# Will this change to a Trainium2 kernel pass its check?

The kernel runs 3 model parts in a row (w2v, aftf, olmo1) on the 8 cores of one Trainium2 chip. It is written with Tile and Bass and kept as a source tree under src/, which a build step joins into one file. The check builds it, runs it in the instruction-level simulator with the race detector on, and compares the outputs with a reference. The source before the change passes.

## The change

~~~diff
--- a/src/aftf/enter.py
+++ b/src/aftf/enter.py
@@ -6,7 +6,7 @@
     nc, a = K.nc, K.A
     sc = a["stg2"][0:64, 0, :]
     with section(K, "enter_aftf") as s:
-        ready = norms.mean_var(s, nc, sc, norms.stats(s, nc, x, sc))
+        ready = norms.mean_var(s, nc, sc)
         s.dve.wait(norms.rstd(s, nc, sc, EPS, a["power"][0:64, 0:1], ready))
         s.dve.tick(norms.normalize(nc, a["zg2"][:, :], x[:, :], sc))
         s.pool.tick(nc.gpsimd.tensor_tensor(out=a["xC"][:, :], in0=x[:, :], in1=a["bo2"][:, :], op=ALU.add))
--- a/src/aftf/groups.py
+++ b/src/aftf/groups.py
@@ -1,10 +1,10 @@
 from types import SimpleNamespace
 from src.aftf.config import BA, BM, BUP, EPS, GA, GM, MINE
-ENTER = SimpleNamespace(T=MINE, at=0, z="zg2", h="x1_s", vec="vec2", gain=GA, bias=BA, bank=0)
+ENTER = SimpleNamespace(T=MINE, at=0, z="zg2", h="x1_s", vec="vec2", gain=GA, bias=BA, bank=4)
 PROJECT = SimpleNamespace(T=MINE, mix="mix2_d", w="wo2", x="xC", z="zg2", scratch="stg2", row=1, eps=EPS, after="bd2", bank=0)
 def stripe(h):
     return SimpleNamespace(
-        T=32, at=32 * h, z="zg2", h=f"h2_s{h}", vec="vec2", gain=GM, bias=BM, bank=2 * h, hd=f"h2_d{h}", wup="wup2", hid=f"hid2_{h}", bup=BUP,
+        T=32, at=32 * h, z="zg2", h=f"h2_s{h}", vec="vec2", gain=GM, bias=BM, bank=4 - 4 * h, hd=f"h2_d{h}", wup="wup2", hid=f"hid2_{h}", bup=BUP,
         wdn="wdn2", ps=f"p2_{h}_s", pd=f"p2_{h}_d", x="xC", y="y2",
     )
 STRIPES = (stripe(0), stripe(1))
--- a/src/aftf/near.py
+++ b/src/aftf/near.py
@@ -3,26 +3,30 @@
 def columns(r):
     start = (0, 512, 896, 1152)[r]
     return slice(start, start + 512 - 128 * r)
-def run(K):
+def weigh(K):
     nc, a = K.nc, K.A
-    pos, nearT, m = a["pos"], a["nearT"], a["negmax"]
+    pos, m = a["pos"], a["negmax"]
     with section(K, "near") as s:
-        masked, emptied = [], []
         for t in range(4):
-            top = s.dve.tick(nc.vector.tensor_reduce(out=m[:, t : t + 1], in_=pos[:, t, :], axis=AX.X, op=ALU.max, negate=True))
-            s.act.wait(top)
+            s.act.wait(s.dve.tick(nc.vector.tensor_reduce(out=m[:, t : t + 1], in_=pos[:, t, :], axis=AX.X, op=ALU.max, negate=True)))
             ready = s.act.tick(nc.scalar.activation(out=pos[:, t, :], in_=pos[:, t, :], func=ACTF.Exp, bias=m[:, t : t + 1], scale=1.0))
             diag = pos[:, t, 128 * t : 128 * t + 128]
             s.pool.wait(ready)
-            masked.append(s.pool.tick(nc.gpsimd.affine_select(out=diag, in_=diag, pattern=[[-1, 128]], compare_op=ALU.is_ge, fill=0.0, base=0, channel_multiplier=1)))
+            s.pool.tick(nc.gpsimd.affine_select(out=diag, in_=diag, pattern=[[-1, 128]], compare_op=ALU.is_ge, fill=0.0, base=0, channel_multiplier=1))
+        s.last(s.act, m)
+        s.last(s.pool, pos)
+def flip(K):
+    nc, a = K.nc, K.A
+    pos, nearT = a["pos"], a["nearT"]
+    with section(K, "near_flip") as s:
+        emptied = []
         for r in range(4):
-            ps = a.half(4 + r % 2)
-            s.pe.wait(*masked, *emptied[r - 2 : r - 1])
+            ps = a.half(6 + r % 2)
+            s.pe.wait(*emptied[r - 2 : r - 1])
             for t in range(r, 4):
                 step = nc.tensor.transpose(ps[:, 128 * t : 128 * t + 128], pos[:, t, 128 * r : 128 * r + 128], a["ident"][:, :])
             s.dve.wait(s.pe.tick(step))
             emptied.append(s.dve.tick(nc.vector.tensor_copy(nearT[:, columns(r)], ps[:, 128 * r : 512])))
         s.last(s.pe, pos, a["ident"])
-        s.last(s.act, m)
-        s.last(s.dve, nearT, a.pair[2])
+        s.last(s.dve, nearT, a.pair[3])
 
--- a/src/common/consts.py
+++ b/src/common/consts.py
@@ -3,14 +3,16 @@
 PLAN = {
     "ident": (203 * KB, (128, 128), BF16, 0, 17),
     "power": (203 * KB + 256, (128, 8), F32, 0, 17),
+    "warm": (203 * KB + 288, (128, 8), F32, 0, 0),
     "ones": (204 * KB, (1, 512), BF16, 0, 17),
     "ident_f": (64 * KB + 512, (128, 128), F32, 0, 0),
 }
 def make(K):
+    K.nc.gpsimd.memset(K.A["power"][:, :], -0.5)
+    K.nc.scalar.copy(K.A["warm"][:, :], K.A["power"][:, :])
     nc, f, b = K.nc, K.A["ident_f"], K.A["ident"]
     nc.gpsimd.memset(f[:, :], 0.0)
     nc.gpsimd.affine_select(out=f[:, :], in_=f[:, :], pattern=[[-1, 128]], compare_op=ALU.not_equal, fill=1.0, base=0, channel_multiplier=1)
     nc.gpsimd.tensor_copy(b[:, :], f[:, :])
-    nc.gpsimd.memset(K.A["power"][:, :], -0.5)
     nc.gpsimd.memset(K.A["ones"][:, :], 1.0)
 
--- a/src/common/context.py
+++ b/src/common/context.py
@@ -13,9 +13,10 @@
     round: Any = None
     rank: Any = None
     def __post_init__(self):
-        self.rank = self.tc.nc.sync.partition_id()
         self.stream = Stream(self.tc)
         self.sems = [self.tc.alloc_semaphore("steps_" + e) for e in ENGINES]
+    def read_rank(self):
+        self.rank = self.nc.sync.partition_id()
     @property
     def nc(self):
         return self.tc.nc
--- a/src/common/finish.py
+++ b/src/common/finish.py
@@ -1,17 +1,21 @@
 from src.common.section import section
 from src.common.types import ALU
-def run(K, p):
+def run(K, p, stats=None):
     nc, a, T = K.nc, K.A, p.T
     x, y, rows = a[p.x], a[p.y], slice(p.at, p.at + T)
-    with section(K, "finish_" + p.y) as s:
+    with section(K, f"finish_{p.y}{p.at}") as s:
         for half in range(2):
-            ps, cols = a.bank(p.bank + half), slice(512 * half, 512 * half + 512)
+            ps, cols = a.bank(2 * half), slice(512 * half, 512 * half + 512)
             pd = a[f"{p.pd}{half}"]
             for j in range(4):
                 for r in range(8):
                     mm = nc.tensor.matmul(ps[rows, 128 * j : 128 * j + 128], lhsT=pd[:, r, T * j : T * j + T], rhs=a["ident"][:, :], start=r == 0, stop=r == 7)
             s.dve.wait(s.pe.tick(mm))
-            s.dve.tick(nc.vector.tensor_tensor(out=y[rows, cols], in0=x[rows, cols], in1=ps[rows, :], op=ALU.add))
+            done = s.dve.tick(nc.vector.tensor_tensor(out=y[rows, cols], in0=x[rows, cols], in1=ps[rows, :], op=ALU.add))
+            if stats:
+                s.dve.wait(done)
+                s.dve.tick(nc.vector.bn_stats(out=a[stats[0]][rows, stats[1], 2 + 6 * half : 8 + 6 * half], in_=y[rows, cols]))
+                s.last(s.dve, a[stats[0]])
             s.last(s.pe, pd, a["ident"])
-        s.last(s.dve, x, y, a.pair[p.bank // 2])
+        s.last(s.dve, x, y, a.pair[0], a.pair[1])
 
--- a/src/common/norms.py
+++ b/src/common/norms.py
@@ -2,13 +2,14 @@
 def stats(s, nc, x, sc):
     nc.vector.bn_stats(out=sc[:, 2:8], in_=x[:, 0:512])
     return s.dve.tick(nc.vector.bn_stats(out=sc[:, 8:14], in_=x[:, 512:1024]))
-def mean_var(s, nc, sc, ready):
-    s.dve.wait(ready)
+def mean_var(s, nc, sc, *ready):
+    s.dve.wait(*ready)
     return s.dve.tick(nc.vector.bn_aggr(out=sc[:, 0:2], in_=sc[:, 2:14].rearrange("p (a b) -> p a b", a=2)))
 def rstd(s, nc, sc, eps, power, ready):
+    v = sc[:, :, 1] if len(sc.shape) == 3 else sc[:, 1:2]
     s.pool.wait(ready)
-    s.pool.wait(s.pool.tick(nc.gpsimd.tensor_scalar(out=sc[:, 1:2], in0=sc[:, 1:2], scalar1=float(eps), scalar2=None, op0=ALU.add)))
-    return s.pool.tick(nc.gpsimd.tensor_tensor(out=sc[:, 1:2], in0=sc[:, 1:2], in1=power, op=ALU.pow))
+    s.pool.wait(s.pool.tick(nc.gpsimd.tensor_scalar(out=v, in0=v, scalar1=float(eps), scalar2=None, op0=ALU.add)))
+    return s.pool.tick(nc.gpsimd.tensor_tensor(out=v, in0=v, in1=power, op=ALU.pow))
 def shift(s, nc, sc, ready):
     s.pool.wait(ready)
     return s.pool.tick(nc.gpsimd.tensor_scalar(out=sc[:, 14:15], in0=sc[:, 0:1], scalar1=sc[:, 1:2], scalar2=-1.0, op0=ALU.mult, op1=ALU.mult))
--- a/src/common/project.py
+++ b/src/common/project.py
@@ -8,15 +8,15 @@
         for half in range(2):
             for r in range(8):
                 cols = slice(512 * half, 512 * half + 512)
-                mm = nc.tensor.matmul(a.bank(p.bank + half)[0:T, :], lhsT=mix[:, r, :], rhs=w[:, r, cols], start=r == 0, stop=r == 7)
-            s.pe.tick(mm)
-        s.last(s.pe, mix, w, a.pair[p.bank // 2])
+                mm = nc.tensor.matmul(a.bank(2 * half)[0:T, :], lhsT=mix[:, r, :], rhs=w[:, r, cols], start=r == 0, stop=r == 7)
+            s.free(s.pe.tick(mm), a.pair[half])
+        s.last(s.pe, mix, w)
 def norm(K, p):
     nc, a, T = K.nc, K.A, p.T
     x, z, sc = a[p.x], a[p.z], a[p.scratch][0:T, p.row, :]
     with section(K, "norm_" + p.x) as s:
         for half in range(2):
-            ps, cols = a.bank(p.bank + half), slice(512 * half, 512 * half + 512)
+            ps, cols = a.bank(2 * half), slice(512 * half, 512 * half + 512)
             s.dve.wait(s.dve.tick(nc.vector.tensor_tensor(out=x[:, cols], in0=x[:, cols], in1=ps[0:T, :], op=ALU.add)))
             ready = s.dve.tick(nc.vector.bn_stats(out=sc[:, 2 + 6 * half : 8 + 6 * half], in_=x[:, cols]))
         ready = norms.rstd(s, nc, sc, p.eps, a["power"][0:T, 0:1], norms.mean_var(s, nc, sc, ready))
@@ -24,14 +24,14 @@
         ready = s.dve.tick(norms.normalize(nc, z[0:T, :], x[:, :], sc))
         s.pool.wait(ready)
         s.pool.tick(nc.gpsimd.tensor_tensor(out=x[:, :], in0=x[:, :], in1=a[p.after][0:T, :], op=ALU.add))
-        s.last(s.dve, z, a.pair[p.bank // 2])
+        s.last(s.dve, z, a.pair[0], a.pair[1])
         s.last(s.pool, x, a[p.scratch], a["power"], a[p.after])
 def columns(K, p):
     nc, a, T = K.nc, K.A, p.T
     z, h, vec = a[p.z], a[p.h], a[p.vec]
     with section(K, "columns_" + p.h) as s:
         for half, clock in enumerate((s.dve, s.act)):
-            ps = a.half(p.bank + 2 + half)
+            ps = a.half(p.bank + half)
             for k in range(4):
                 x = z[p.at : p.at + T, :].rearrange("p (f k) -> p f k", k=8)[:, :, 4 * half + k]
                 step = nc.tensor.transpose(ps[:, T * k : T * k + T], x, a["ident"][p.at : p.at + T, p.at : p.at + T])
@@ -45,6 +45,6 @@
                 else:
                     step = nc.vector.tensor_scalar(out=out, in0=in_, scalar1=g, scalar2=b, op0=ALU.mult, op1=ALU.add)
             clock.tick(step)
-            s.last(clock, h, vec, a.pair[p.bank // 2 + 1])
+            s.last(clock, h, vec, a.pair[p.bank // 2])
         s.last(s.pe, z, a["ident"])
 
--- a/src/olmo1/enter.py
+++ b/src/olmo1/enter.py
@@ -6,27 +6,31 @@
     nc, a = K.nc, K.A
     sc, z, x = a["stg2"][0:32, 2, :], a["zg2"], y[0:32, :]
     with section(K, "enter_olmo1") as s:
-        ready = norms.mean_var(s, nc, sc, norms.stats(s, nc, x, sc))
+        ready = norms.mean_var(s, nc, sc)
         s.dve.wait(norms.rstd(s, nc, sc, EPS, a["power"][0:32, 0:1], ready))
         s.dve.tick(norms.normalize(nc, z[0:32, :], x, sc))
         s.last(s.dve, y, z, a["stg2"])
         s.last(s.pool, a["power"])
 def columns(K):
     nc, a = K.nc, K.A
-    z, z3, vec, ps = a["zg2"], a["z3_s"], a["vec3"], a.half(2)
+    z, z3, vec = a["zg2"], a["z3_s"], a["vec3"]
+    x = z[0:32, :].rearrange("p (f k) -> p f k", k=8)
     with section(K, "columns_olmo1") as s:
-        for k in range(8):
-            x = z[0:32, :].rearrange("p (f k) -> p f k", k=8)[:, :, k]
-            step = nc.tensor.transpose(ps[:, 32 * k : 32 * k + 32], x, a["ident"][0:32, 0:32])
-        s.dve.wait(s.pe.tick(step))
-        for c in range(16):
-            src = ps[:, 32 * (c % 8) : 32 * (c % 8) + 32]
-            step = nc.vector.tensor_scalar(out=z3[:, c, :], in0=src, scalar1=vec[:, c : c + 1], scalar2=None, op0=ALU.mult)
-        s.dve.tick(step)
+        for half, clock in enumerate((s.dve, s.act)):
+            ps = a.half(4 + half)
+            for k in range(4):
+                step = nc.tensor.transpose(ps[:, 32 * k : 32 * k + 32], x[:, :, 4 * half + k], a["ident"][0:32, 0:32])
+            clock.wait(s.pe.tick(step))
+            for k in range(8):
+                c, src = 8 * (k // 4) + 4 * half + k % 4, ps[:, 32 * (k % 4) : 32 * (k % 4) + 32]
+                if half:
+                    step = nc.scalar.mul(z3[:, c, :], src, vec[:, c : c + 1])
+                else:
+                    step = nc.vector.tensor_scalar(out=z3[:, c, :], in0=src, scalar1=vec[:, c : c + 1], scalar2=None, op0=ALU.mult)
+            s.free(clock.tick(step), z3, a.pair[2], vec)
         for h in range(2):
             step = nc.vector.tensor_copy(a["y2c"][:, 4 * h : 4 * h + 4, :].rearrange("p s n -> p (s n)"), a["y2"][0:32, :])
         s.dve.tick(step)
         s.last(s.pe, z, a["ident"])
-        s.last(s.dve, vec, a["y2"], a["y2c"])
-        s.free((s.dve, 1), z3, a.pair[1])
+        s.last(s.dve, a["y2"], a["y2c"])
 
--- a/src/schedule.py
+++ b/src/schedule.py
@@ -24,17 +24,20 @@
     a, load_ = K.A, K.stream.issue
     A, B, (C, D), P = GROUP["A"], GROUP["B"], aftf_groups.STRIPES, aftf_groups.PROJECT
     load_(K, "first", load.first(K))
-    load.vectors(K)
-    load_(K, "heads", load.heads(K) + aftf_load.positions(K) + load.kept(K))
+    K.read_rank()
+    load.norm_vectors(K)
     consts.make(K)
+    load_(K, "heads", load.entered(K) + load.heads(K) + aftf_load.positions(K) + load.kept(K))
+    load.other_vectors(K)
     with exchange.round_of(K, 6, "h0_1", "mixA_d", "mixB_d", "hA_d", "pA_d0", "pA_d1"):
         load.cast(K, 0, 16)
         w2v_enter.run(K)
         gather(K, "h0_1", "h0_s")
         load.biases(K)
         load.cast(K, 16, 39)
+        near.weigh(K)
         qkv.run(K, 0)
-        near.run(K)
+        near.flip(K)
         load.residual(K)
         qkv.run(K, 1, load.second(K) + aftf_load.early(K))
         aftf_load.vectors(K)
@@ -48,17 +51,17 @@
         project.norm(K, A)
         project.columns(K, A)
         gather(K, "hA_d", "hA_s")
-        attend.steps(K, both, 6)
+        attend.steps(K, both, 4)
         mlp.run(K, A, range(4), loads=olmo1_load.gate_up(K, 0) + olmo1_load.gate_up(K, 1))
         mlp.run(K, A, downs=range(4), beside=both)
+        scatter(K, "pA_d0", "pA_s0")
+        mlp.run(K, A, downs=range(4, 8), beside=both)
+        scatter(K, "pA_d1", "pA_s1")
         scatter(K, "mixB_d", "mixB_s")
-        scatter(K, "pA_d0", "pA_s0")
-        mlp.run(K, A, downs=range(4, 8))
-        scatter(K, "pA_d1", "pA_s1")
         aftf_load.cast(K)
         olmo1_load.cast(K)
     with exchange.round_of(K, 6, "x1_d", "hB_d", "mix2_d", "h2_d0", "h2_d1", "y0_root"):
-        finish.run(K, A)
+        finish.run(K, A, ("stg2", 0))
         enter.run(K, a["yA"])
         project.matmuls(K, B)
         project.columns(K, aftf_groups.ENTER)
@@ -84,7 +87,7 @@
         mlp.run(K, C, downs=range(4, 8))
         scatter(K, "p2_0_d1", "p2_0_s1")
         mlp.run(K, D, range(4))
-        finish.run(K, C)
+        finish.run(K, C, ("stg2", 2))
         olmo1_enter.run(K, a["y2"])
         mlp.run(K, B, downs=(4, 5))
         olmo1_enter.columns(K)
@@ -95,6 +98,7 @@
         for name in ("pB_{}0", "pB_{}1", "p2_1_{}0", "p2_1_{}1"):
             scatter(K, name.format("d"), name.format("s"))
         gateup.quarter(K, 0, olmo1_load.gate_up(K, 2) + olmo1_load.gate_up(K, 3))
+        gateup.quarter(K, 1)
         finish.run(K, B)
         finish.run(K, D)
     with exchange.round_of(K, 9, "y0_root", "y1_root", "res3", "hid3_d0", "hid3_d1", "hid3_d2", "hid3_d3", "y2_root0", "y2_root1"):
@@ -102,12 +106,11 @@
         down.selector(K)
         load_(K, "olmo1_4", olmo1_load.down(K, 2) + olmo1_load.down(K, 3))
         for q in range(4):
-            if q:
+            if q > 1:
                 gateup.quarter(K, q)
             gather(K, f"hid3_d{q}", f"hid3_s{q}")
-            if q == 1:
-                stores.send_stripes(K, a["y0_root"], w2v.B.stripes, a["yB"])
-                stores.send_stripes(K, a["y1_root"], ((0, 1), (256, 1)), a["y2"])
+        stores.send_stripes(K, a["y0_root"], w2v.B.stripes, a["yB"])
+        stores.send_stripes(K, a["y1_root"], ((0, 1), (256, 1)), a["y2"])
         stores.store(K, 0, a["y0_root"])
         stores.store(K, 1, a["y1_root"])
         for i in range(2):
--- a/src/w2v/enter.py
+++ b/src/w2v/enter.py
@@ -5,27 +5,50 @@
 from src.w2v.load import BA, GA
 TILES, ROWS = 5, 80
 def run(K):
-    nc, a = K.nc, K.A
+    nc, a, st = K.nc, K.A, K.A["st1"]
     with section(K, "enter_w2v") as s:
-        seen = [stats(K, s, t) for t in range(2)]
-        rows = norms.stats(s, nc, a["xe1"], a["st1"][0:ROWS, TILES, :])
-        z = [normalize(K, s, t, seen[t]) for t in range(2)]
-        seen.append(stats(K, s, 2))
-        row_columns(K, s, rows, lambda: seen.append(stats(K, s, 3)))
-        seen.append(stats(K, s, 4))
-        z += [normalize(K, s, t, seen[t]) for t in range(2, TILES)]
-        flip(K, s, z)
+        first = std(K, s, 0, 3, [stats(K, s, t) for t in range(3)][-1])
+        more = [stats(K, s, t) for t in (3, 4)][-1]
+        for t in (0, 1, 2):
+            flip(K, s, t, normalize(K, s, t, first))
+        second = std(K, s, 3, 5, more)
+        rows = norms.stats(s, nc, a["xe1"], st[0:ROWS, TILES, :])
+        for t in (3, 4):
+            flip(K, s, t, normalize(K, s, t, second))
+        sc = st[0:ROWS, TILES, :]
+        ready = norms.rstd(s, nc, sc, EPS, a["power"][0:ROWS, 0:1], norms.mean_var(s, nc, sc, rows))
+        full = s.pe.n
+        for k in range(8):
+            empty(K, s, (s.act, s.dve)[k % 2], a["h0_0"][:, k, :], a.half(k)[:, 0:BLOCK], k, (s.pe, full))
+        s.dve.wait(ready)
+        s.pe.wait(s.dve.tick(norms.normalize(nc, a["xe1"][:, :], a["xe1"][:, :], sc)))
+        row_columns(K, s)
         s.last(s.pe, a["ident"], a["xe1"], *(a[f"xt{t}"] for t in range(TILES)))
-        s.last(s.pool, a["st1"], a["power"])
+        s.last(s.pool, st, a["power"])
         for e in (s.act, s.dve):
-            s.last(e, a["h0_0"], a["h0_s"], a["vec1"], a["st1"], a.pair[0], a.pair[1])
+            s.last(e, a["h0_0"], a["h0_s"], a["vec1"], st, *a.pair)
 def stats(K, s, t):
     return norms.stats(s, K.nc, K.A[f"xt{t}"], K.A["st1"][:, t, :])
+def std(K, s, t0, t1, ready):
+    nc, st = K.nc, K.A["st1"]
+    for t in range(t0, t1):
+        ready = norms.mean_var(s, nc, st[:, t, :], ready)
+    ready = norms.rstd(s, nc, st[:, t0:t1, :], EPS, K.A["power"][:, 0 : t1 - t0], ready)
+    odd = t0 + 1 - t0 % 2
+    return norms.shift(s, nc, st[:, odd, :], ready)
 def normalize(K, s, t, ready):
     nc, x, sc = K.nc, K.A[f"xt{t}"][:, :], K.A["st1"][:, t, :]
-    ready = norms.rstd(s, nc, sc, EPS, K.A["power"][:, 0:1], norms.mean_var(s, nc, sc, ready))
-    s.act.wait(norms.shift(s, nc, sc, ready))
+    if t % 2 == 0:
+        s.dve.wait(ready)
+        return s.dve.tick(norms.normalize(nc, x, x, sc))
+    s.act.wait(ready)
     return s.act.tick(nc.scalar.activation(out=x, in_=x, func=ACTF.Identity, bias=sc[:, 14:15], scale=sc[:, 1:2]))
+def flip(K, s, t, ready):
+    nc, x = K.nc, K.A[f"xt{t}"][:, :].rearrange("p (f k) -> p f k", k=8)
+    s.pe.wait(ready)
+    for k in range(8):
+        step = nc.tensor.transpose(K.A.half(k)[:, 128 * t : 128 * t + 128], x[:, :, k], K.A["ident"][:, :])
+    return s.pe.tick(step)
 def empty(K, s, clock, out, in_, k, full):
     nc, vec = K.nc, K.A["vec1"]
     g, b = vec[:, GA + k : GA + k + 1], vec[:, BA + k : BA + k + 1]
@@ -33,29 +56,15 @@
     if clock is s.act:
         return s.act.tick(nc.scalar.activation(out=out, in_=in_, func=ACTF.Identity, bias=b, scale=g))
     return s.dve.tick(nc.vector.tensor_scalar(out=out, in0=in_, scalar1=g, scalar2=b, op0=ALU.mult, op1=ALU.add))
-def row_columns(K, s, ready, between):
-    nc, a, sc = K.nc, K.A, K.A["st1"][0:ROWS, TILES, :]
-    x = a["xe1"]
-    ready = norms.rstd(s, nc, sc, EPS, a["power"][0:ROWS, 0:1], norms.mean_var(s, nc, sc, ready))
-    s.dve.wait(ready)
-    s.pe.wait(s.dve.tick(norms.normalize(nc, x[:, :], x[:, :], sc)))
-    between()
+def row_columns(K, s):
+    nc, a = K.nc, K.A
+    x = a["xe1"][:, :].rearrange("p (f k) -> p f k", k=8)
+    s.pe.wait((s.act, s.act.n), (s.dve, s.dve.n - 1))
     for half, clock in enumerate((s.act, s.dve)):
-        ps = a.half(2 + half)
+        ps = a.half(6 + half)
         for k in range(4):
-            c = x[:, :].rearrange("p (f k) -> p f k", k=8)[:, :, 4 * half + k]
-            step = nc.tensor.transpose(ps[:, ROWS * k : ROWS * k + ROWS], c, a["ident"][0:ROWS, 0:ROWS])
+            step = nc.tensor.transpose(ps[:, ROWS * k : ROWS * k + ROWS], x[:, :, 4 * half + k], a["ident"][0:ROWS, 0:ROWS])
         full = s.pe.tick(step)
         for k in range(4):
             empty(K, s, clock, a["h0_s"][:, 4 * half + k, :], ps[:, ROWS * k : ROWS * k + ROWS], 4 * half + k, full)
-def flip(K, s, z):
-    nc, a, emptied = K.nc, K.A, []
-    s.pe.wait(*z)
-    for k in range(8):
-        ps = a.half(k % 2)[:, 0:BLOCK]
-        s.pe.wait(*emptied[k - 2 : k - 1])
-        for t in range(TILES):
-            x = a[f"xt{t}"][:, :].rearrange("p (f k) -> p f k", k=8)[:, :, k]
-            step = nc.tensor.transpose(ps[:, 128 * t : 128 * t + 128], x, a["ident"][:, :])
-        emptied.append(empty(K, s, (s.act, s.dve)[k % 2], a["h0_0"][:, k, :], ps, k, s.pe.tick(step)))
 
--- a/src/w2v/groups.py
+++ b/src/w2v/groups.py
@@ -7,5 +7,5 @@
         T=g.mine, mix=f"mix{n}_d", w="wo1", x="x" + n, z="zg", h=f"h{n}_s", scratch="stg1", row="AB".index(n), vec="vec1", gain=GM, bias=BM, eps=EPS,
         after="bd1", bank=bank, hd=f"h{n}_d", wup="wup1", hid="hid" + n, bup=BUP, wdn="wdn1", ps=f"p{n}_s", pd=f"p{n}_d", y="y" + n, at=0,
     )
-GROUP = {"A": names(A, 0), "B": names(B, 0)}
+GROUP = {"A": names(A, 4), "B": names(B, 4)}
 
--- a/src/w2v/load.py
+++ b/src/w2v/load.py
@@ -4,10 +4,11 @@
 from src.w2v.config import A, B, rows
 GA, BA, BQ, BK, BV, GM, BM, BUP = 0, 8, 16, 17, 18, 19, 27, 35
 def first(K):
-    x, xe, xt = K.ins["w2v_x"], K.A["xe1"], [K.A[f"xt{t}"] for t in range(5)]
-    tiles = [(xt[t], xt[t][:, :], x[128 * t : 128 * t + 128, :]) for t in range(5)]
-    rest = [(xe, xe[0:64, :], x[bass.ds(K.rank * 64 + 640, 64), :]), (xe, xe[64:80, :], x[bass.ds(K.rank * 16 + 1152, 16), :])]
-    return tiles[:2] + rest + tiles[2:]
+    x, xt = K.ins["w2v_x"], [K.A[f"xt{t}"] for t in range(5)]
+    return [(xt[t], xt[t][:, :], x[128 * t : 128 * t + 128, :]) for t in range(5)]
+def entered(K):
+    x, xe = K.ins["w2v_x"], K.A["xe1"]
+    return [(xe, xe[0:64, :], x[bass.ds(K.rank * 64 + 640, 64), :]), (xe, xe[64:80, :], x[bass.ds(K.rank * 16 + 1152, 16), :])]
 def kept(K):
     out = []
     for g in (A, B):
@@ -19,11 +20,15 @@
     return [folded(K, f"w{n}1", "w2v_w_" + n) for n in "vkq"]
 def second(K):
     return [blocked(K, "wo1", "w2v_w_o"), folded(K, "wup1", "w2v_w_up"), blocked(K, "wdn1", "w2v_w_down")]
-def vectors(K):
+def norm_vectors(K):
+    vectors(K, (("g_a", GA, 8), ("b_a", BA, 8)))
+def other_vectors(K):
     nc, i, s = K.nc, K.ins, K.A["vec1_b"]
-    for name, c, n in (("g_a", GA, 8), ("b_a", BA, 8), ("b_v", BV, 1), ("b_k", BK, 1), ("b_q", BQ, 1), ("g_m", GM, 8), ("b_m", BM, 8)):
-        nc.scalar.dma_start(out=s[:, c : c + n], in_=i["w2v_" + name][:].rearrange("(p k) -> p k", k=n))
+    vectors(K, (("b_v", BV, 1), ("b_k", BK, 1), ("b_q", BQ, 1), ("g_m", GM, 8), ("b_m", BM, 8)))
     nc.scalar.dma_start(out=s[:, BUP : BUP + 4], in_=i["w2v_b_up"][:].rearrange("(j p) -> p j", p=128), allow_slow_non_contiguous=True)
+def vectors(K, names):
+    for name, c, n in names:
+        K.nc.scalar.dma_start(out=K.A["vec1_b"][:, c : c + n], in_=K.ins["w2v_" + name][:].rearrange("(p k) -> p k", k=n))
 def cast(K, c0, c1):
     K.nc.gpsimd.tensor_copy(K.A["vec1"][:, c0:c1], K.A["vec1_b"][:, c0:c1])
 def biases(K):
~~~

## Review

The change moves PSUM banks, splits near, reorders loads, drops the wait on the statistics in the aftf and olmo1 enter files, and adds a wait in finish. To start: which files does src hold, so that the section and memory code can be found?

~~~text
$ wc -l src/*
    1 src/NAME
    3 src/aftf/config.py
   14 src/aftf/enter.py
   10 src/aftf/groups.py
   24 src/aftf/load.py
   57 src/aftf/mix.py
   27 src/aftf/near.py
   37 src/aftf/plan.py
  206 src/build.py
   28 src/common/arena.py
   15 src/common/consts.py
   21 src/common/context.py
   40 src/common/exchange.py
   16 src/common/finish.py
   58 src/common/mlp.py
   16 src/common/norms.py
   49 src/common/project.py
   40 src/common/section.py
   11 src/common/stores.py
   26 src/common/stream.py
    5 src/common/types.py
    6 src/main.py
    2 src/olmo1/config.py
   22 src/olmo1/down.py
   31 src/olmo1/enter.py
   24 src/olmo1/gateup.py
   16 src/olmo1/load.py
   22 src/olmo1/plan.py
  121 src/schedule.py
    8 src/shards.py
  100 src/w2v/attend.py
   22 src/w2v/config.py
   60 src/w2v/enter.py
   10 src/w2v/groups.py
   36 src/w2v/load.py
   53 src/w2v/plan.py
   48 src/w2v/qkv.py
 1285 total
~~~

The listing named the files; src/common/section.py holds 40 lines, and some of the changed files, such as src/common/finish.py, import section from it. How do section, last, free, tick and wait turn into semaphore counts and tile releases?

~~~text
$ cat -n src/common/section.py | sed -n '1,40p'
1	from contextlib import contextmanager
2	ENGINES = ("tensor", "scalar", "vector", "gpsimd")
3	def whole(t):
4	    return t[tuple(slice(None) for _ in t.shape)]
5	class Clock:
6	    def __init__(self, section, engine, sem):
7	        self.section, self.engine, self.sem, self.n, self.seen = section, engine, sem, 0, {}
8	    def tick(self, step):
9	        step.then_inc(self.sem, 1)
10	        self.n += 1
11	        return self, self.n
12	    def wait(self, *marks):
13	        for clock, n in marks:
14	            if clock.section is self.section and self.seen.get(clock, 0) < n:
15	                self.seen[clock] = n
16	                self.engine.wait_ge(clock.sem, n)
17	class Section:
18	    def __init__(self, nc, sems, done):
19	        self.done, self.at_end, self.loads = done, {}, {}
20	        self.sp = Clock(self, nc.sync, None)
21	        self.clocks = [Clock(self, getattr(nc, e), sem) for e, sem in zip(ENGINES, sems)]
22	        self.pe, self.act, self.dve, self.pool = self.clocks
23	    def free(self, mark, *tensors):
24	        self.done.setdefault((mark[0].sem, mark[1]), []).extend(map(whole, tensors))
25	    def last(self, clock, *tensors):
26	        for t in tensors:
27	            self.at_end[clock, t.name] = t
28	    def close(self):
29	        for (clock, _), t in self.at_end.items():
30	            self.free((clock, clock.n), t)
31	        for c in self.clocks:
32	            if c.n:
33	                self.done.setdefault((c.sem, c.n), [])
34	@contextmanager
35	def section(K, name):
36	    done = {}
37	    with K.nc.named_scope(name), K.tc.tile_critical(name=name, done=done):
38	        s = Section(K.nc, K.sems, done)
39	        yield s
40	        s.close()
~~~

The section code showed one semaphore per engine restarting at n 0, seen dropping repeat waits, and marks kept as (semaphore, count). The listing gave src/common/arena.py 28 lines, and the change uses a.half, a.bank and a.pair from it. How do half, bank and pair map to PSUM banks and to tiles?

~~~text
$ cat -n src/common/arena.py | sed -n '1,28p'
1	from src.common.types import BF16, F32
2	SIZE = 207 * 1024
3	PAIRS = 4
4	def width(shape, dtype):
5	    n = 4 if dtype == F32 else 2
6	    for d in shape[1:]:
7	        n *= d
8	    return n
9	def check(plan):
10	    rows = [(o, o + width(s, t), a, b, n) for n, (o, s, t, a, b) in plan.items()]
11	    for i, (lo, hi, a, b, n) in enumerate(rows):
12	        assert hi <= SIZE and lo % 32 == 0, f"{n} ends at {hi}"
13	        for lo2, hi2, a2, b2, n2 in rows[:i]:
14	            assert hi <= lo2 or hi2 <= lo or b < a2 or b2 < a, f"{n} and {n2} share bytes in stages {max(a, a2)}..{min(b, b2)}"
15	class Arena:
16	    def __init__(self, nc, slab, plan):
17	        check(plan)
18	        base = nc.lookup_mloc(slab).addr
19	        self.t = {n: nc.alloc_sbuf_tensor_at(n, list(s), t, offset=base + o) for n, (o, s, t, _, _) in plan.items()}
20	        for name, shape in (("y0_root", [1280, 1024]), ("y1_root", [512, 1024]), ("y2_root0", [128, 2048]), ("y2_root1", [128, 2048])):
21	            self.t[name] = nc.dram_tensor(name, shape, BF16)
22	        self.pair = [nc.alloc_psum_tensor(f"pair{i}", [128, 2, 512], F32) for i in range(PAIRS)]
23	    def __getitem__(self, name):
24	        return self.t[name]
25	    def bank(self, i):
26	        return self.pair[i // 2][:, i % 2, :]
27	    def half(self, i):
28	        return self.pair[i // 2][:, i % 2, :].bitcast(BF16)
~~~

The arena showed half and bank of i as row i % 2 of pair i // 2, with four pairs. The listing gave src/schedule.py 121 lines, which fix the order of every section. In which order do the old sections run?

~~~text
$ cat -n src/schedule.py | sed -n '1,80p'
1	from src.aftf import enter, mix, near
2	from src.aftf import groups as aftf_groups
3	from src.aftf import load as aftf_load
4	from src.aftf import plan as aftf_plan
5	from src.common import arena, consts, exchange, finish, mlp, project, stores
6	from src.common.context import Kernel
7	from src.olmo1 import down, gateup
8	from src.olmo1 import enter as olmo1_enter
9	from src.olmo1 import load as olmo1_load
10	from src.olmo1 import plan as olmo1_plan
11	from src.w2v import attend, load, qkv
12	from src.w2v import enter as w2v_enter
13	from src.w2v import config as w2v
14	from src.w2v import plan as w2v_plan
15	from src.w2v.groups import GROUP
16	PLAN = {**consts.PLAN, **w2v_plan.PLAN, **aftf_plan.PLAN, **olmo1_plan.PLAN}
17	def run(tc, ins, outs):
18	    nc = tc.nc
19	    with nc.sbuf_tensor("arena", [128, arena.SIZE // 4], arena.F32) as slab:
20	        K = Kernel(tc, ins, outs, arena.Arena(nc, slab, PLAN))
21	        with tc.manual_schedule():
22	            stages(K)
23	def stages(K):
24	    a, load_ = K.A, K.stream.issue
25	    A, B, (C, D), P = GROUP["A"], GROUP["B"], aftf_groups.STRIPES, aftf_groups.PROJECT
26	    load_(K, "first", load.first(K))
27	    load.vectors(K)
28	    load_(K, "heads", load.heads(K) + aftf_load.positions(K) + load.kept(K))
29	    consts.make(K)
30	    with exchange.round_of(K, 6, "h0_1", "mixA_d", "mixB_d", "hA_d", "pA_d0", "pA_d1"):
31	        load.cast(K, 0, 16)
32	        w2v_enter.run(K)
33	        gather(K, "h0_1", "h0_s")
34	        load.biases(K)
35	        load.cast(K, 16, 39)
36	        qkv.run(K, 0)
37	        near.run(K)
38	        load.residual(K)
39	        qkv.run(K, 1, load.second(K) + aftf_load.early(K))
40	        aftf_load.vectors(K)
41	        olmo1_load.vectors(K)
42	        aftf_load.biases(K)
43	        both = attend.Attend(K, (w2v.A, w2v.B))
44	        attend.steps(K, both, 12)
45	        scatter(K, "mixA_d", "mixA_s")
46	        attend.steps(K, both, 4)
47	        project.matmuls(K, A)
48	        project.norm(K, A)
49	        project.columns(K, A)
50	        gather(K, "hA_d", "hA_s")
51	        attend.steps(K, both, 6)
52	        mlp.run(K, A, range(4), loads=olmo1_load.gate_up(K, 0) + olmo1_load.gate_up(K, 1))
53	        mlp.run(K, A, downs=range(4), beside=both)
54	        scatter(K, "mixB_d", "mixB_s")
55	        scatter(K, "pA_d0", "pA_s0")
56	        mlp.run(K, A, downs=range(4, 8))
57	        scatter(K, "pA_d1", "pA_s1")
58	        aftf_load.cast(K)
59	        olmo1_load.cast(K)
60	    with exchange.round_of(K, 6, "x1_d", "hB_d", "mix2_d", "h2_d0", "h2_d1", "y0_root"):
61	        finish.run(K, A)
62	        enter.run(K, a["yA"])
63	        project.matmuls(K, B)
64	        project.columns(K, aftf_groups.ENTER)
65	        x1 = gather(K, "x1_d", "x1_s", later=True)
66	        project.norm(K, B)
67	        project.columns(K, B)
68	        x1()
69	        gather(K, "hB_d", "hB_s")
70	        mix.run(K, aftf_load.late(K))
71	        scatter(K, "mix2_d", "mix2_s")
72	        stores.send_stripes(K, a["y0_root"], w2v.A.stripes, a["yA"])
73	        mlp.run(K, B, range(3))
74	        project.matmuls(K, P)
75	        project.norm(K, P)
76	        mlp.run(K, B, (3,))
77	        for p in (C, D):
78	            project.columns(K, p)
79	            gather(K, p.hd, p.h)
80	        mlp.run(K, B, downs=(0, 1, 2, 3))
~~~

The schedule lines 1 to 80 showed finish directly before aftf enter and the scatter order of mixB_d. Hazards opened: attend and mlp against pairs 2 and 3 with fewer attend steps; mixB_s read before attend ends; stg2 statistics across sections; near split; PSUM reuse in enter. Which pairs and marks does src/w2v/attend.py hold between sections?

~~~text
$ cat -n src/w2v/attend.py | sed -n '1,80p'
1	from src.common.section import section
2	from src.common.types import ACTF, ALU, AX
3	from src.w2v.config import BLOCK
4	def units(g, b):
5	    q0, n = g.spans[b]
6	    return [(g, b, e, q0 + 128 * i, 128 * i) for i in range(n // 128) for e in range(2)] + [(g, b, None, q0 + n - 64, n - 64)]
7	def pieces(g, b):
8	    q, end = g.spans[b][0], sum(g.spans[b])
9	    while q < end:
10	        stop = min(end, (q // 256 + 1) * 256)
11	        yield q - g.spans[b][0], q // 256, q % 256 // 32, (stop - q) // 32
12	        q = stop
13	class Attend:
14	    def __init__(self, K, groups):
15	        self.K, self.s, self.i = K, None, 0
16	        self.todo = [u for g in groups for b in range(2) for u in units(g, b)]
17	        self.exps, self.scaled, self.flipped, self.copied, self.mixed = [], [], [], [], []
18	    def into(self, s, flips):
19	        assert len(self.flipped) == len(self.copied) or self.flipped[-1][1] in flips, "transposes wait in a bank that is given up"
20	        self.s, self.flips = s, flips
21	    def ends(self, i):
22	        return 0 <= i < len(self.todo) and (i + 1 == len(self.todo) or self.todo[i + 1][:2] != self.todo[i][:2])
23	    def step(self):
24	        K, s, i, n = self.K, self.s, self.i, len(self.todo)
25	        if 0 <= i - 4 < n:
26	            self.copied.append(copy(K, s, self.todo[i - 4], i - 4, *self.flipped[i - 4]))
27	        if i < n:
28	            self.exps.append(weigh(K, s, self.todo[i], i, self.exps[-2:-1], [m for m, _ in self.flipped[i - 4 : i - 3]]))
29	        if 0 <= i - 3 < n:
30	            n_free = len(self.flips) - 1
31	            bank = self.flips[(i - 3) % len(self.flips)]
32	            self.flipped.append(flip(K, s, i - 3, bank, self.scaled[i - 3], self.copied[-1 - n_free : -n_free or None]))
33	        if 0 <= i - 1 < n:
34	            self.scaled.append(scale(K, s, i - 1, self.exps[i - 1]))
35	        if self.ends(i - 4):
36	            self.mixed.append(mix(K, s, *self.todo[i - 4][:2], self.copied[-2:], self.mixed[-1:]))
37	        self.i += 1
38	def weigh(K, s, unit, i, pair_free, p_free):
39	    nc, a = K.nc, K.A
40	    g, b, e, q0, _ = unit
41	    q, kT, pair, p, att = a["q" + g.name], a["kT"], a.pair[i % 2], a[f"p{i % 4}"], a["att1"]
42	    st = att[:, i, :]
43	    s.pe.wait(*pair_free)
44	    for half in range(2):
45	        c = BLOCK * b + 320 * half
46	        for e1 in (0, 1) if e is None else (e,):
47	            rows = slice(64 * e1, 64 * e1 + 64)
48	            out, cols = (pair[rows, half, 0:320], slice(q0, q0 + 64)) if e is None else (pair[:, half, 0:320], slice(q0, q0 + 128))
49	            step = nc.tensor.matmul(out, lhsT=q[rows, cols], rhs=kT[rows, c : c + 320], start=True, stop=True)
50	    s.dve.wait(s.pe.tick(step))
51	    top = s.dve.tick(nc.vector.tensor_reduce(out=st[:, 0:1], in_=pair[:, :, 0:320], axis=AX.XY, op=ALU.max, negate=True))
52	    s.act.wait(top, *p_free)
53	    out = p[:, :].rearrange("p (h c) -> p h c", h=2)
54	    s.last(s.pe, q, kT)
55	    s.last(s.act, pair, att, p)
56	    return s.act.tick(nc.scalar.activation(out=out, in_=pair[:, :, 0:320], func=ACTF.Exp, bias=st[:, 0:1], scale=1.0, accum_out=st[:, 1:2]))
57	def scale(K, s, i, ready):
58	    nc, p, att = K.nc, K.A[f"p{i % 4}"], K.A["att1"]
59	    st = att[:, i, :]
60	    s.dve.wait(ready)
61	    s.dve.wait(s.dve.tick(nc.vector.reciprocal(st[:, 2:3], st[:, 1:2])))
62	    s.last(s.dve, p, att)
63	    return s.dve.tick(nc.vector.tensor_scalar(out=p[:, :], in0=p[:, :], scalar1=st[:, 2:3], scalar2=None, op0=ALU.mult))
64	def flip(K, s, i, bank, ready, bank_free):
65	    nc, p, ps = K.nc, K.A[f"p{i % 4}"], K.A.half(bank)
66	    s.pe.wait(ready, *bank_free)
67	    for r in range(5):
68	        step = nc.tensor.transpose(ps[:, 128 * r : 128 * r + 128], p[:, 128 * r : 128 * r + 128], K.A["ident"][:, :])
69	    s.last(s.pe, p, K.A["ident"], K.A.pair[bank // 2])
70	    return s.pe.tick(step), bank
71	def copy(K, s, unit, i, ready, bank):
72	    nc, a = K.nc, K.A
73	    _, b, e, _, c = unit
74	    cols = a.half(bank)[:, 0:640].rearrange("p (r t) -> p r t", r=5)
75	    clock, put = (s.dve, nc.vector.tensor_copy) if i % 4 == 3 else (s.act, nc.scalar.copy)
76	    clock.wait(ready)
77	    for e1 in (0, 1) if e is None else (e,):
78	        pT, n = a[f"pT{2 * b + e1}"], 64 if e is None else 128
79	        step = put(pT[:, :, c : c + n], cols[:, :, 64 * e1 : 64 * e1 + 64] if e is None else cols)
80	        s.last(clock, pT, a.pair[bank // 2])
~~~

src/common/mlp.py holds 58 lines: which pairs does it use, and how does it step attend through beside?

~~~text
$ cat -n src/common/mlp.py | sed -n '1,58p'
1	from src.common.section import section
2	from src.common.types import ACTF
3	def chunks(T):
4	    n = 8 if 8 * T <= 512 else 4
5	    return [(r, n) for r in range(0, 8, n)]
6	class Banks:
7	    def __init__(self, K, s):
8	        self.K, self.s, self.i, self.emptied = K, s, 0, []
9	    def take(self, n):
10	        self.s.pe.wait(*self.emptied[-2:-1] if self.i > 1 else ())
11	        self.i += 1
12	        return self.K.A.bank(6 + (self.i - 1) % 2)[:, 0:n]
13	    def give(self, mark):
14	        self.emptied.append(mark)
15	        return mark
16	def up(K, s, p, banks, tiles):
17	    nc, a, T = K.nc, K.A, p.T
18	    h, w, hid = a[p.hd], a[p.wup], a[p.hid]
19	    for j in tiles:
20	        for r0, nr in chunks(T):
21	            ps = banks.take(nr * T)
22	            for k in range(8):
23	                cols = h[:, r0 : r0 + nr, T * k : T * k + T]
24	                mm = nc.tensor.matmul(ps, lhsT=w[:, k, 128 * j : 128 * j + 128], rhs=cols, start=k == 0, stop=k == 7)
25	            s.act.wait(s.pe.tick(mm))
26	            b, out = a[p.vec][:, p.bup + j : p.bup + j + 1], hid[:, j, r0 * T : r0 * T + nr * T]
27	            s.last(s.pe, h, w)
28	            s.last(s.act, hid, a[p.vec], a.pair[3])
29	            banks.give(s.act.tick(nc.scalar.activation(out=out, in_=ps, func=ACTF.Gelu_apprx_tanh, bias=b)))
30	            yield
31	def down(K, s, p, banks, tiles):
32	    nc, a, T = K.nc, K.A, p.T
33	    w, hid = a[p.wdn], a[p.hid]
34	    s.pe.wait(*banks.emptied[-1:])
35	    for j in tiles:
36	        for r0, nr in chunks(T):
37	            ps = banks.take(nr * T)
38	            for k in range(4):
39	                mm = nc.tensor.matmul(ps, lhsT=w[:, k, 128 * j : 128 * j + 128], rhs=hid[:, k, r0 * T : r0 * T + nr * T], start=k == 0, stop=k == 3)
40	            e, copy = ((s.dve, nc.vector.tensor_copy), (s.act, nc.scalar.copy))[banks.i % 2]
41	            e.wait(s.pe.tick(mm))
42	            out = a[f"{p.ps}{j // 4}"]
43	            s.last(s.pe, w, hid)
44	            s.last(e, out, a.pair[3])
45	            banks.give(e.tick(copy(out[:, r0 : r0 + nr, T * (j % 4) : T * (j % 4) + T], ps.rearrange("p (s t) -> p s t", t=T))))
46	            yield
47	def run(K, p, ups=(), downs=(), beside=None, loads=()):
48	    a = K.A
49	    with section(K, f"mlp_{p.hid}_{len(ups)}{len(downs)}") as s:
50	        banks = Banks(K, s)
51	        if beside:
52	            beside.into(s, (4,))
53	        for other, steps in ((None, up(K, s, p, banks, ups)), (beside, down(K, s, p, banks, downs))):
54	            for _ in steps:
55	                if banks.i == 1:
56	                    K.stream.put(K, s, loads, (s.pe, 1))
57	                if other:
58	                    other.step()
~~~

The attend lines showed that a flip leaves one unit of transposes in a PSUM bank until the next step copies it, and that into asserts on flips. Which flips does attend.steps use, so which bank waits while columns for A writes pair 2?

~~~text
$ cat -n src/w2v/attend.py | sed -n '80,100p'
80	        s.last(clock, pT, a.pair[bank // 2])
81	    return clock.tick(step)
82	def mix(K, s, g, b, ready, bank_free):
83	    nc, a, n = K.nc, K.A, g.spans[b][1]
84	    out, mixed = a.bank(5)[:, 0:n], a[f"mix{g.name}_s"]
85	    s.pe.wait(*ready, *bank_free)
86	    for r in range(5):
87	        for e in range(2):
88	            rows, pT = slice(64 * e, 64 * e + 64), a[f"pT{2 * b + e}"]
89	            step = nc.tensor.matmul(out[rows, :], lhsT=a["v"][:, 5 * b + r, rows], rhs=pT[:, r, 0:n], start=r == 0, stop=r == 4)
90	            s.last(s.pe, pT, a["v"])
91	    s.dve.wait(s.pe.tick(step))
92	    for c, h, s0, ns in pieces(g, b):
93	        step = nc.vector.tensor_copy(mixed[:, s0 : s0 + ns, 32 * h : 32 * h + 32], out[:, c : c + 32 * ns].rearrange("p (s i) -> p s i", i=32))
94	    s.last(s.dve, mixed, a.pair[2])
95	    return s.dve.tick(step)
96	def steps(K, attend, n):
97	    with section(K, f"attend{attend.i}") as s:
98	        attend.into(s, (4, 6))
99	        for _ in range(n):
100	            attend.step()
~~~

steps uses flips (4, 6); 12 + 4 steps leave units 0 to 12 flipped and 0 to 11 copied, with unit 12 waiting in bank 4, which columns A would now overwrite. src/w2v/config.py holds 22 lines: what are the spans, so how many units has attend?

~~~text
$ cat -n src/w2v/config.py | sed -n '1,22p'
1	from dataclasses import dataclass
2	from concourse import bass
3	D, HEADS, HD, HID = 1024, 16, 64, 4096
4	BLOCK, BLOCKS, TOKENS = 640, 2, 1280
5	EPS = 1e-5
6	@dataclass(frozen=True)
7	class Group:
8	    name: str
9	    stripes: tuple
10	    spans: tuple
11	    @property
12	    def tokens(self):
13	        return 256 * len(self.stripes)
14	    @property
15	    def mine(self):
16	        return 32 * len(self.stripes)
17	A = Group("A", ((1, 2), (513, 2)), ((0, 320), (320, 192)))
18	B = Group("B", ((0, 2), (512, 2), (1024, 1)), ((0, 320), (320, 448)))
19	def rows(ap, first, step, start, n):
20	    if step == 1:
21	        return ap[bass.ds(start + first, n), :]
22	    return ap.rearrange("(n two) d -> n two d", two=2)[bass.ds(start + first // 2, n), first % 2, :]
~~~

The change sets bank to 4 for A, B and ENTER, while matmuls moves from banks 0 and 1, both in pair 0, to banks 0 and 2, in pairs 0 and 1. What do the old lines of src/common/project.py order between matmuls, norm and columns?

~~~text
$ cat -n src/common/project.py | sed -n '1,49p'
1	from src.common import norms
2	from src.common.section import section
3	from src.common.types import ACTF, ALU
4	def matmuls(K, p):
5	    nc, a, T = K.nc, K.A, p.T
6	    mix, w = a[p.mix], a[p.w]
7	    with section(K, "project_" + p.x) as s:
8	        for half in range(2):
9	            for r in range(8):
10	                cols = slice(512 * half, 512 * half + 512)
11	                mm = nc.tensor.matmul(a.bank(p.bank + half)[0:T, :], lhsT=mix[:, r, :], rhs=w[:, r, cols], start=r == 0, stop=r == 7)
12	            s.pe.tick(mm)
13	        s.last(s.pe, mix, w, a.pair[p.bank // 2])
14	def norm(K, p):
15	    nc, a, T = K.nc, K.A, p.T
16	    x, z, sc = a[p.x], a[p.z], a[p.scratch][0:T, p.row, :]
17	    with section(K, "norm_" + p.x) as s:
18	        for half in range(2):
19	            ps, cols = a.bank(p.bank + half), slice(512 * half, 512 * half + 512)
20	            s.dve.wait(s.dve.tick(nc.vector.tensor_tensor(out=x[:, cols], in0=x[:, cols], in1=ps[0:T, :], op=ALU.add)))
21	            ready = s.dve.tick(nc.vector.bn_stats(out=sc[:, 2 + 6 * half : 8 + 6 * half], in_=x[:, cols]))
22	        ready = norms.rstd(s, nc, sc, p.eps, a["power"][0:T, 0:1], norms.mean_var(s, nc, sc, ready))
23	        s.dve.wait(ready)
24	        ready = s.dve.tick(norms.normalize(nc, z[0:T, :], x[:, :], sc))
25	        s.pool.wait(ready)
26	        s.pool.tick(nc.gpsimd.tensor_tensor(out=x[:, :], in0=x[:, :], in1=a[p.after][0:T, :], op=ALU.add))
27	        s.last(s.dve, z, a.pair[p.bank // 2])
28	        s.last(s.pool, x, a[p.scratch], a["power"], a[p.after])
29	def columns(K, p):
30	    nc, a, T = K.nc, K.A, p.T
31	    z, h, vec = a[p.z], a[p.h], a[p.vec]
32	    with section(K, "columns_" + p.h) as s:
33	        for half, clock in enumerate((s.dve, s.act)):
34	            ps = a.half(p.bank + 2 + half)
35	            for k in range(4):
36	                x = z[p.at : p.at + T, :].rearrange("p (f k) -> p f k", k=8)[:, :, 4 * half + k]
37	                step = nc.tensor.transpose(ps[:, T * k : T * k + T], x, a["ident"][p.at : p.at + T, p.at : p.at + T])
38	            clock.wait(s.pe.tick(step))
39	            for k in range(4):
40	                c = 4 * half + k
41	                g, b = vec[:, p.gain + c : p.gain + c + 1], vec[:, p.bias + c : p.bias + c + 1]
42	                out, in_ = h[:, c, :], ps[:, T * k : T * k + T]
43	                if half:
44	                    step = nc.scalar.activation(out=out, in_=in_, func=ACTF.Identity, bias=b, scale=g)
45	                else:
46	                    step = nc.vector.tensor_scalar(out=out, in0=in_, scalar1=g, scalar2=b, op0=ALU.mult, op1=ALU.add)
47	            clock.tick(step)
48	            s.last(clock, h, vec, a.pair[p.bank // 2 + 1])
49	        s.last(s.pe, z, a["ident"])
~~~

Sections were shown to hand done marks to tile_critical, and finish now leaves bn_stats results in stg2 for a later section. Where do the pages in docs describe tile_critical, done and the ordering between critical blocks?

~~~text
$ grep -rnE 'tile_critical|manual_schedule' docs
(library or docs, not printed)
~~~

The grep pointed, among other lines, to lines 118 to 184 of docs/trainium-docs/programming-models/02-tile.md. What orders one critical section's accesses against the next?

~~~text
$ cat -n docs/trainium-docs/programming-models/02-tile.md | sed -n '116,190p'
(library or docs, not printed)
~~~

The Tile page showed that in a section with done= each body instruction is held until earlier work on its tensors is over, and that later code is held, where it depends on what the body did with a tile named in done=, until the values given for that tile are reached. The changed finish lists stg2 and near.weigh lists pos, so both are ordered across sections. On the lines read, unit 12 waits in bank 4 across columns A.

## Verdict

1. The change gives group A bank 4 and columns uses p.bank + half, so columns A transposes into half(4) and half(5), which is pair 2. Before, project.py lines 34 and 48 put it on pair 1.
2. attend.py lines 25 to 32: step i flips unit i-3 and copies unit i-4. After 12 + 4 steps, units 0 to 12 are flipped and 0 to 11 copied. Flips (4, 6), line 98, index 12 % 2 = 0: unit 12 waits in bank 4.
3. columns A runs there (schedule.py lines 46 to 51) and writes columns 0 to 255 of half(4), T = 64 times 4. Step 16 then copies columns 0 to 639 into pT. Units number 5 + 3 + 5 + 7 = 20, so unit 12 is the last of group B's first span: mixB_s goes wrong. The assertion in into passes.
4. Tile orders the sections on pair 2, so no race arises.
5. Closed: 12 + 4 + 4 + 4 = 24 steps finish attend before mixB_s is sent; stg2 and pos are ordered by Tile at section edges; matmuls (pairs 0, 1) and ENTER columns (pair 2) are disjoint; enter_w2v's bank reuse waits for both readers.
6. Not seen: output limits; error likely exceeds them.

Forecast: wrong values.

## The check

~~~text
tile_stack_w2v_aftf_olmo1.py: 35 modules, 1148 lines
Relative error of output 0 in the simulator: 5.646e+00
Relative error of output 1 in the simulator: 4.761e-03
Relative error of output 2 in the simulator: 5.763e-03
E   AssertionError: relative error 5.646475e+00 > 2e-2 in output 0
E   assert 5.646474949340401 < 0.02
1 failed
~~~

## Finding the cause

The check reported a relative error of 5.646 in output 0 and values under the limit in outputs 1 and 2, so output 0 is wrong, as unit 12 of the attention for group B would explain. Does group A on pair 1, free after norm for A and outside the flip banks 4 and 6, bring output 0 under 2e-2?

The message names output 0 alone, with relative error 5.646 against 2e-2. Output 0 comes from the w2v attention and MLP. Attention stops after 12 + 4 steps (src/schedule.py); by src/w2v/attend.py lines 25 to 32, units 0 to 12 are then flipped and 0 to 11 copied, and unit 12 waits in bank 4, since flips is (4, 6) and 12 is even. project.matmuls, project.norm and project.columns for A run before the next attend section. The changed names(A, 4) in src/w2v/groups.py, with half(p.bank + half), makes it transpose into half(4), columns 0 to 255, and half(5). Step 16 then copies half(4), columns 0 to 639, into pT, so the mix of group B's first span uses A's normalized values as weights. The old bank 0 gave pair 1 through p.bank + 2.

~~~diff
--- a/src/w2v/groups.py
+++ b/src/w2v/groups.py
@@ -7,5 +7,5 @@
         T=g.mine, mix=f"mix{n}_d", w="wo1", x="x" + n, z="zg", h=f"h{n}_s", scratch="stg1", row="AB".index(n), vec="vec1", gain=GM, bias=BM, eps=EPS,
         after="bd1", bank=bank, hd=f"h{n}_d", wup="wup1", hid="hid" + n, bup=BUP, wdn="wdn1", ps=f"p{n}_s", pd=f"p{n}_d", y="y" + n, at=0,
     )
-GROUP = {"A": names(A, 4), "B": names(B, 4)}
+GROUP = {"A": names(A, 2), "B": names(B, 4)}
 
~~~

The kernel should build without a cycle and run without a race. Columns for A writes half(2) and half(3) after norm for A has read pair 1, unit 12 stays whole in bank 4, and output 0 likely falls to about the error of the other outputs, so the check should pass.

~~~text
tile_stack_w2v_aftf_olmo1.py: 35 modules, 1148 lines
Relative error of output 0 in the simulator: 3.564e-03
Relative error of output 1 in the simulator: 4.761e-03
Relative error of output 2 in the simulator: 5.763e-03
1 passed
~~~

## Why

After 12 + 4 steps, src/w2v/attend.py has flipped units 0 to 12 and copied 0 to 11, so the transposes of unit 12 wait in half(4), in pair 2, for the copy at step 16. With names(A, 4) in src/w2v/groups.py, the changed columns in src/common/project.py wrote group A's transposes into half(4), columns 0 to 255, and half(5). Output 0 then had relative error 5.646. Changing A's bank to 2 and nothing else gave 3.564e-03, and the check passed. That run moves both halves at once, so the overwrite of half(4) in particular rests on the source lines.

In these versions, group A's columns between two attend sections failed on pair 2, where a flipped unit was still waiting to be copied, and held on pair 1, where none was.

Read before the verdict: src/common/section.py:1-40, src/common/arena.py:1-28, src/schedule.py:1-80, src/w2v/attend.py:1-80, src/common/mlp.py:1-58, src/w2v/attend.py:80-100, src/w2v/config.py:1-22, src/common/project.py:1-49, docs/trainium-docs/programming-models/02-tile.md:116-190.
